# Will this change to a Trainium2 kernel pass its check?

The kernel runs 3 model parts in a row (fnetl, yuan, dsdec) on the 8 cores of one Trainium2 chip. It is written with Tile and Bass and kept as a source tree under src/, which a build step joins into one file. The check builds it, runs it in the instruction-level simulator with the race detector on, and compares the outputs with a reference. The source before the change passes.

## The change

~~~diff
--- a/src/dsdec/plan.py
+++ b/src/dsdec/plan.py
@@ -8,7 +8,7 @@
 def bufs():
     def b(name, shape, dtype, born, dies, landing=False, on=""):
         return Buf("d." + name, shape, dtype, STEP[born], STEP[dies], landing, on)
-    late = ("att", "sum"), ("o", "mlp"), ("o", "query")
+    late = ("mlp", "mlp"), ("mlp", "query"), ("mlp", "query")
     cache = []
     for i, (load, turn) in enumerate(late):
         cache += [
@@ -19,10 +19,10 @@
         ]
     return cache + [
         b("wq", (P, 16, HEADS * 192), BF16, "att", "query"),
-        b("wkv", (P, 16, KV), BF16, "sum", "query"),
-        b("uk", (P, CC, HEADS * P), BF16, "att", "sum"),
-        b("ukT", (P, HEADS, LAT), BF16, "sum", "query"),
-        b("uv", (P, CC, HEADS * P), BF16, "sum", "mix"),
+        b("wkv", (P, 16, KV), BF16, "att", "query"),
+        b("uk", (P, CC, HEADS * P), BF16, "att", "mlp"),
+        b("ukT", (P, HEADS, LAT), BF16, "mlp", "query"),
+        b("uv", (P, CC, HEADS * P), BF16, "mlp", "mix"),
         b("turner", (P, P), BF16, "norm1", "query"),
         b("wo", (P, HEADS, 2048), BF16, "mix", "mix"),
         b("wgu", (P, 16, 2, 2 * HALF), BF16, "attend", "end"),
@@ -77,11 +77,10 @@
         return lambda t, ins: pieces(t[:], tiles(ins["dsdec_" + name][:, :]))
     load("uk", heads("w_uk"), "att")
     load("wq", whole("w_q"), "att")
-    cache(0, "att")
-    cache(1, "o")
-    load("wkv", whole("w_kv"), "sum")
-    load("uv", heads("w_uv"), "sum")
-    cache(2, "o")
+    load("wkv", whole("w_kv"), "att")
+    for b in range(SEQS):
+        cache(b, "mlp")
+    load("uv", heads("w_uv"), "mlp")
     load("wgu", lambda t, ins: gate_up_parts(t, ins["dsdec_w_gate"], ins["dsdec_w_up"]), "attend")
     load("wo", whole("w_o"), "mix")
     for u in range(2):
--- a/src/schedule.py
+++ b/src/schedule.py
@@ -3,7 +3,7 @@
 from src.common import exchange, order, setup, vectors
 from src.common.kit import Kit
 from src.common.steps import STEP
-from src.common.types import ACT
+from src.common.types import ACT, BF16
 from src.dsdec import attend as dsdec_attend
 from src.dsdec import cache, finish, newtoken, query
 from src.dsdec import plan as dsdec_plan
@@ -72,7 +72,6 @@
     attend.last_scores(k, 0)
     scored = attend.bulk_scores(k, (4, 5))
     attend.last_mix(k, (1, 2))
-    k.stream.pump(STEP["att"])
     order.run(attend.bulk_softmax(k, scored))
     k.nc.scalar.preload_act_table(ACT.Silu)
     k.warm(1.5)
@@ -81,27 +80,28 @@
     order.run(bulk_o.project(k, FILL))
     norm2.added(k, "even", parts)
     norm2.normed(k, "even")
-    k.stream.pump(STEP["o"])
     k.warm(2)
     bulk_o.attended(k, (4, 5, 6))
-    k.stream.pump(STEP["sum"])
-    k.stream.pump(STEP["mlp"])
+    k.stream.gate(k.sb["y.x2T"][:1, 0, :16].bitcast(BF16))
+    k.stream.pump(STEP["att"])
     k.warm(2)
     thin_path.gate_up(k, (0, 1))
+    k.stream.gate(k.sb["y.s"][64:65, :32])
+    k.stream.pump(STEP["mlp"])
     k.warm(1)
     thin_path.down(k, (2, 3))
     order.run(cache.turn_up_keys(k, FILL))
-    order.run(cache.turn_cache(k, 0, FILL))
-    thin_path.finish(k, (0, 1))
     k.filler.add("norms", bulk_mlp.token_norms(k, (4, 5)))
     k.filler.add("gate_up", bulk_mlp.gate_up(k, FILL))
-    k.filler.fill(3)
+    k.filler.fill(6)
+    thin_path.finish(k, (0, 1))
+    k.filler.fill(6)
 def dsdec(k):
     query.run(k, (0, 1, 2, 3))
     for par in ("odd", "even"):
         norm2.store(k, par)
-    order.run(cache.turn_cache(k, 1, FILL))
-    order.run(cache.turn_cache(k, 2, FILL))
+    for b in range(3):
+        order.run(cache.turn_cache(k, b, FILL))
     norm2.output(k)
     k.filler.finish("gate_up")
     k.stream.pump(STEP["attend"])
~~~

## Review

The diff moves stream pumps in src/schedule.py, adds k.stream.gate calls and moves cache turns and filler work. This look asks how the full current schedule orders these steps around the changed hunks.

~~~text
$ cat -n src/schedule.py | sed -n '40,119p'
40	    vectors.columns(k)
41	    norm1.fold(k, 2)
42	    vectors.run(k)
43	    norm1.residual(k)
44	    prepare.masks(k)
45	    prepare.swap(k)
46	    cache.pads(k)
47	    cache.rotation(k)
48	    order.run(mlp.up(k, "odd", (0, 1, 2, 3)))
49	    k.stream.gate(k.sb["f.hT.odd"][:1, 0, :32])
50	    k.stream.pump(STEP["norm1"])
51	    order.run(mlp.down(k, "odd", (0, 1, 2, 3)))
52	    order.run(mlp.up(k, "even", FILL))
53	    fold = prepare.fold(k)
54	    order.run(itertools.islice(fold, prepare.ON_DVE))
55	    norm2.added(k, "odd", norm2.sums(k, "odd", (0, 1)))
56	    norm2.normed(k, "odd")
57	    k.filler.add("down.even", mlp.down(k, "even", FILL, send=False))
58	    k.filler.fill(3.5)
59	    handover.send(k, (2, 3))
60	    order.run(fold)
61	    handover.send_residual(k, 0)
62	    k.filler.finish("down.even")
63	    prepare.tables(k, 1)
64	    k.warm(1.5)
65	def yuan(k):
66	    qkv.begin(k)
67	    for j in range(3):
68	        mlp.scatter(k, "even", j)
69	    qkv.run(k)
70	    k.stream.gate(k.sb["y.plain"][:1, 0, :32])
71	    k.stream.pump(STEP["qkv"])
72	    attend.last_scores(k, 0)
73	    scored = attend.bulk_scores(k, (4, 5))
74	    attend.last_mix(k, (1, 2))
75	    k.stream.pump(STEP["att"])
76	    order.run(attend.bulk_softmax(k, scored))
77	    k.nc.scalar.preload_act_table(ACT.Silu)
78	    k.warm(1.5)
79	    order.run(attend.bulk_mix(k, scored, (6, 7, 4, 5)))
80	    parts = norm2.sums(k, "even", (2, 3))
81	    order.run(bulk_o.project(k, FILL))
82	    norm2.added(k, "even", parts)
83	    norm2.normed(k, "even")
84	    k.stream.pump(STEP["o"])
85	    k.warm(2)
86	    bulk_o.attended(k, (4, 5, 6))
87	    k.stream.pump(STEP["sum"])
88	    k.stream.pump(STEP["mlp"])
89	    k.warm(2)
90	    thin_path.gate_up(k, (0, 1))
91	    k.warm(1)
92	    thin_path.down(k, (2, 3))
93	    order.run(cache.turn_up_keys(k, FILL))
94	    order.run(cache.turn_cache(k, 0, FILL))
95	    thin_path.finish(k, (0, 1))
96	    k.filler.add("norms", bulk_mlp.token_norms(k, (4, 5)))
97	    k.filler.add("gate_up", bulk_mlp.gate_up(k, FILL))
98	    k.filler.fill(3)
99	def dsdec(k):
100	    query.run(k, (0, 1, 2, 3))
101	    for par in ("odd", "even"):
102	        norm2.store(k, par)
103	    order.run(cache.turn_cache(k, 1, FILL))
104	    order.run(cache.turn_cache(k, 2, FILL))
105	    norm2.output(k)
106	    k.filler.finish("gate_up")
107	    k.stream.pump(STEP["attend"])
108	    newtoken.run(k, 3)
109	    dsdec_attend.queries(k, 0)
110	    scored = dsdec_attend.scores(k, 1)
111	    k.filler.add("down", bulk_mlp.down(k, FILL))
112	    k.filler.fill(1.5)
113	    total = dsdec_attend.soften(k, *scored)
114	    dsdec_attend.flip(k, (0, 3))
115	    dsdec_attend.mix(k, total, 1)
116	    k.stream.pump(STEP["mix"])
117	    k.filler.fill(3.5)
118	    finish.mixed(k, (0, 2, 3))
119	    finish.project(k, 1)
~~~

The schedule shows turn_cache 0 before thin_path.finish now, and all three after query.run in the change; filler grows from 3 to 6 plus 6. This look asks, from the diff's plan hunk, what lifetimes and load steps the cache buffers have.

~~~text
$ cat -n src/dsdec/plan.py | sed -n '1,80p'
1	from src.common.arena import Buf
2	from src.common.steps import STEP
3	from src.common.stream import Load, down_parts, gate_up_parts, pieces, tiles
4	from src.common.types import BF16, CORES, F32, P
5	from src.dsdec.config import CC, HALF, HEADS, KV, LAT, PAD, ROT, ROW, S, SEQS, SI
6	BLOCKS = 3
7	ROWS = SEQS * PAD
8	def bufs():
9	    def b(name, shape, dtype, born, dies, landing=False, on=""):
10	        return Buf("d." + name, shape, dtype, STEP[born], STEP[dies], landing, on)
11	    late = ("att", "sum"), ("o", "mlp"), ("o", "query")
12	    cache = []
13	    for i, (load, turn) in enumerate(late):
14	        cache += [
15	            b(f"lat{i}", (P, SI, LAT), BF16, load, "attend"),
16	            b(f"rot{i}", (P, SI, ROT), BF16, load, turn),
17	            b(f"latT{i}", (P, CC, S), BF16, turn, "attend"),
18	            b(f"rotT{i}", (ROT, S), BF16, turn, "attend"),
19	        ]
20	    return cache + [
21	        b("wq", (P, 16, HEADS * 192), BF16, "att", "query"),
22	        b("wkv", (P, 16, KV), BF16, "sum", "query"),
23	        b("uk", (P, CC, HEADS * P), BF16, "att", "sum"),
24	        b("ukT", (P, HEADS, LAT), BF16, "sum", "query"),
25	        b("uv", (P, CC, HEADS * P), BF16, "sum", "mix"),
26	        b("turner", (P, P), BF16, "norm1", "query"),
27	        b("wo", (P, HEADS, 2048), BF16, "mix", "mix"),
28	        b("wgu", (P, 16, 2, 2 * HALF), BF16, "attend", "end"),
29	        b("wd0", (P, BLOCKS, 2048), BF16, "mix", "end"),
30	        b("wd1", (P, BLOCKS, 2048), BF16, "mix", "end"),
31	        b("gc", (SEQS, LAT), BF16, "start", "attend"),
32	        b("cs", (SEQS, 2, 32), BF16, "start", "attend"),
33	        b("xg", (P, 2, 32), BF16, "gate", "end"),
34	        b("sqt", (P, 2, 32), BF16, "gate", "end"),
35	        b("row", (1, 32), F32, "gate", "end"),
36	        b("junk", (SEQS, LAT), BF16, "attend", "attend"),
37	        b("small", (P, 16), F32, "query", "end"),
38	        b("qn", (P, P), BF16, "query", "query"),
39	        b("kvn", (P, KV), BF16, "query", "query"),
40	        b("qT", (P, 96), BF16, "query", "query"),
41	        b("qsrc", (32, HEADS, ROW), BF16, "query", "attend"),
42	        b("qrow", (SEQS * 16, ROW), BF16, "start", "attend", True),
43	        b("kvrow", (SEQS, CORES, KV), BF16, "start", "attend", True),
44	        b("newrow", (SEQS, ROW), BF16, "attend", "attend"),
45	        b("kr", (SEQS, 2, 2, 32), F32, "attend", "attend"),
46	        b("newT", (P, CC + 1, 4), BF16, "attend", "attend"),
47	        b("qT5", (P, CC + 1, SEQS, PAD), BF16, "norm1", "attend"),
48	        b("own", (ROWS, SEQS), F32, "norm1", "attend"),
49	        b("p", (ROWS, S), BF16, "attend", "attend"),
50	        b("pT", (P, SI, ROWS), BF16, "attend", "attend"),
51	        b("pown", (ROWS, 4), BF16, "attend", "attend"),
52	        b("pnT", (SEQS, ROWS), BF16, "attend", "attend"),
53	        b("crow", (ROWS, LAT), BF16, "attend", "mix"),
54	        b("drow", (SEQS * 16, LAT), BF16, "start", "mix", True),
55	        b("cT", (P, CC, SEQS * 16), BF16, "mix", "mix"),
56	        b("mixT", (P, HEADS, 32), BF16, "norm1", "mix"),
57	        b("part", (P, 512), BF16, "mix", "end"),
58	        b("x2", (P, 2, 32), F32, "gate", "end"),
59	        b("s", (P, HALF), BF16, "last", "end"),
60	        b("hid", (P, HALF), BF16, "last", "end"),
61	        b("hidT", (P, BLOCKS, 64), BF16, "last", "end"),
62	        b("y", (P, 2, 32), BF16, "last", "end"),
63	        b("rows", (32, 256), BF16, "last", "end"),
64	        b("all", (24, CORES, 256), BF16, "start", "end", True),
65	    ]
66	def loads():
67	    out = []
68	    def load(buf, parts, step):
69	        out.append(Load("d." + buf, parts, STEP[step]))
70	    def cache(b, step):
71	        for name in ("lat", "rot"):
72	            past = f"dsdec_{name}_past"
73	            load(f"{name}{b}", lambda t, ins, past=past: pieces(t[:], tiles(ins[past][b])), step)
74	    def heads(name):
75	        return lambda t, ins: pieces(t[:], ins["dsdec_" + name][:, :, :].rearrange("(k p) h e -> p k (h e)", p=P))
76	    def whole(name):
77	        return lambda t, ins: pieces(t[:], tiles(ins["dsdec_" + name][:, :]))
78	    load("uk", heads("w_uk"), "att")
79	    load("wq", whole("w_q"), "att")
80	    cache(0, "att")
~~~

The diff adds two k.stream.gate calls, which read y.x2T and y.s, and pumps att and mlp behind them, without the pumps of o and sum. This look asks where the gate, pump, filler fill, the FILL bank tuple and those two tiles are defined.

~~~text
$ grep -rnE 'def gate|def pump|def fill|FILL =|"x2T"|y\.x2T|y\.s"|b\("s"|"y\." \+|class Stream|class Filler|STEP =|STEPS|def warm' src
src/schedule.py:14:FILL = (4, 5, 6, 7)
src/common/kit.py:11:    def warm(self, us, bank=7):
src/common/stream.py:27:def gate_up_parts(t, gate, up, kts=slice(0, 16)):
src/common/stream.py:36:class Stream:
src/common/stream.py:40:    def gate(self, result):
src/common/stream.py:42:    def pump(self, step, window=WINDOW):
src/common/order.py:2:class Filler:
src/common/order.py:7:    def fill(self, us):
src/common/steps.py:2:STEP = {name: i for i, name in enumerate(ORDER)}
src/common/thin_mlp.py:5:def gate_up(k, shared, w, half, bank):
src/dsdec/plan.py:59:        b("s", (P, HALF), BF16, "last", "end"),
src/dsdec/finish.py:30:def gate_up(k, banks):
src/yuan/bulk_mlp.py:22:def gate_up(k, banks):
src/yuan/bulk_mlp.py:23:    nc, x, r2, gs, hb = (k.nc, *(k.sb["y." + s] for s in ("xall", "r2", "gs", "hb")))
src/yuan/bulk_mlp.py:53:        nc.vector.tensor_tensor(y1T[:, m, :BULK], ps[:, :], k.sb["y.x2T"][:, m, :BULK], op=ALU.add)
src/yuan/thin_path.py:4:def gate_up(k, banks):
src/yuan/thin_path.py:9:    thin_mlp.hidden(k, ps, HALF, rstd, sb["y.s"], sb["y.hid"])
src/yuan/thin_path.py:16:    k.nc.vector.tensor_tensor(y1, thin.own_sum(k, banks[0]), k.sb["y.x2T"][:, :, BULK:], op=ALU.add)
src/yuan/plan.py:9:        return Buf("y." + name, shape, dtype, STEP[born], STEP[dies], landing, on)
src/yuan/plan.py:41:        b("s", (P, HALF), BF16, "mlp", "mlp"),
src/yuan/plan.py:48:        b("x2T", (P, 2, T), F32, "sum", "end"),
src/yuan/plan.py:67:        out.append(Load("y." + buf, parts, STEP[step]))
src/yuan/bulk_o.py:20:    nc, x2T, x2g, sq = k.nc, k.sb["y.x2T"], k.sb["y.x2g"], k.sb["y.sq"]
~~~

The plan shows lat and rot 0 at att, 1 and 2 at o, and x2T born at sum, y.s at mlp. The grep pointed to src/common/stream.py lines 36 to 42. How does gate order a load, how are queue entries waited for, and does pump issue everything up to a step?

~~~text
$ cat -n src/common/stream.py | sed -n '1,75p'
1	from dataclasses import dataclass
2	RING = 24
3	WINDOW = 12
4	DMA = 16
5	PIECE = 704
6	PART = 96 * 1024
7	def cut(dst, src, axis, most):
8	    n = dst.shape[axis]
9	    cuts = -(-n // most)
10	    out = []
11	    for c in range(cuts):
12	        part = (slice(None),) * axis + (slice(c * n // cuts, (c + 1) * n // cuts),)
13	        out.append((dst[part], src[part]))
14	    return out
15	def pieces(dst, src):
16	    out = []
17	    for d, s in cut(dst, src, 2, PIECE):
18	        row = d.shape[2] * 2
19	        out += cut(d, s, 1, max(1, PART // (8 * row)))
20	    return out
21	def tiles(ap):
22	    return ap.rearrange("(k p) n -> p k n", p=128)
23	def down_parts(t, w, half, u):
24	    full = w[u * half : u * half + 256, :].rearrange("(b p) n -> p b n", p=128)
25	    rest = w[u * half + 256 : (u + 1) * half, :].unsqueeze(1)
26	    return pieces(t[:, :2, :], full) + pieces(t[: half - 256, 2:3, :], rest)
27	def gate_up_parts(t, gate, up, kts=slice(0, 16)):
28	    rows = slice(kts.start * 128, kts.stop * 128)
29	    both = [(t[:, : kts.stop - kts.start, i, :], tiles(w[rows, :])) for i, w in enumerate((gate, up))]
30	    return [part for dst, src in both for part in pieces(dst, src)]
31	@dataclass
32	class Load:
33	    buf: str
34	    parts: object
35	    step: int
36	class Stream:
37	    def __init__(self, kit, loads):
38	        self.kit, self.loads, self.turn = kit, list(loads), 0
39	        self.ring = [kit.tc.alloc_semaphore(f"stream{i}") for i in range(RING)]
40	    def gate(self, result):
41	        self.kit.nc.sync.dma_start(out=self.kit.sb["gate"][:, : result.shape[1]], in_=result)
42	    def pump(self, step, window=WINDOW):
43	        kit, parts = self.kit, []
44	        while self.loads and self.loads[0].step <= step:
45	            load = self.loads.pop(0)
46	            tile = kit.sb[load.buf]
47	            parts += [(tile, dst, src) for dst, src in load.parts(tile, kit.ins)]
48	        while parts:
49	            now, parts = parts[:RING], parts[RING:]
50	            self.section(now, window)
51	    def section(self, parts, window):
52	        sync, done, sems = self.kit.nc.sync, {}, []
53	        with self.kit.tc.tile_critical(name=f"stream_{self.turn}", done=done):
54	            for tile, dst, src in parts:
55	                sems.append(self.ring[self.turn % RING])
56	                self.turn += 1
57	                if len(sems) > window:
58	                    sync.wait_ge(sems[-1 - window], DMA)
59	                sync.dma_start(out=dst, in_=src).then_inc(sems[-1], DMA)
60	                done[(sems[-1], DMA)] = [tile]
~~~

Stream.gate is a sync-queue DMA from a result into tile gate, and pump issues loads from the head of the list until one has a later step, in sections of at most 24 pieces. The new gate reads y.s row 64. Does thin_mlp write that row, columns 0 to 31?

~~~text
$ grep -rnE '.*' src/common/thin_mlp.py
1:from src.common import thin
2:from src.common.types import ACT, ALU, GROUP, GROUPS, P
3:def blocks(half):
4:    return [(b, min(P, half - b)) for b in range(0, half, P)]
5:def gate_up(k, shared, w, half, bank):
6:    ps = k.ps.take(bank)
7:    thin.project(k, ps, shared, lambda kt: [w(kt)[:, g // 2, (g % 2) * half : (g % 2 + 1) * half] for g in range(GROUPS)])
8:    return ps
9:def hidden(k, ps, half, rstd, s, hid):
10:    low, high = slice(0, 64), slice(64, P)
11:    k.nc.scalar.activation(s[high, :half], ps[low, :half], ACT.Silu, scale=rstd[low])
12:    k.nc.vector.scalar_tensor_tensor(hid[high, :half], ps[high, :half], rstd[high], s[high, :half], op0=ALU.mult, op1=ALU.mult)
13:def turn_hidden(k, hid, hidT, half, bank):
14:    ps = k.ps.flip((bank,), cols=3 * 64)
15:    for b, (at, n) in enumerate(blocks(half)):
16:        k.nc.tensor.transpose(ps[:n, b * 64 : (b + 1) * 64], hid[64:P, at : at + n], k.ident[64:P, 64:P])
17:    full = 2 * 64
18:    k.nc.vector.tensor_copy(hidT[:, 0:2, :].rearrange("p b r -> p (b r)"), ps[:, :full])
19:    tail = blocks(half)[-1][1]
20:    k.nc.vector.tensor_copy(hidT[:tail, 2, :], ps[:tail, full:])
21:def down(k, hidT, w, half, bank):
22:    ps = k.ps.take(bank)
23:    parts = [(u, b, n) for u in range(2) for b, (_, n) in enumerate(blocks(half))]
24:    for u, b, n in parts:
25:        for g in range(GROUPS):
26:            k.nc.tensor.matmul(
27:                thin.group(ps, g)[:, :],
28:                hidT[:n, b, u * GROUP : (u + 1) * GROUP],
29:                thin.sums_columns(w(u)[:n, b, :], g),
30:                start=(u, b, n) == parts[0],
31:                stop=(u, b, n) == parts[-1],
32:            )
33:    return ps
~~~

hidden writes y.s rows 64 to 127, so the gate reads written bytes. Hazards named: arena overlap from new lifetimes; loads issued at wrong step; PSUM banks shared with the longer filler; a sync queue wait cycle. Which Yuan tiles carry steps sum, mlp and att?

~~~text
$ cat -n src/yuan/plan.py | sed -n '7,85p'
7	def bufs():
8	    def b(name, shape, dtype, born, dies, landing=False, on=""):
9	        return Buf("y." + name, shape, dtype, STEP[born], STEP[dies], landing, on)
10	    return [
11	        b("w3", (P, 3, DK, 256), BF16, "norm1", "qkv"),
12	        b("whigh", (P, 3, DK, 256), BF16, "norm1", "over"),
13	        b("tmp", (P, 2, 2, 3, 256), F32, "down", "over"),
14	        b("gain", (P, 2, DK), F32, "down", "over"),
15	        b("cs", (P, 3, 2, P), BF16, "norm1", "over"),
16	        b("csT", (P, 2, T), F32, "over", "qkv"),
17	        b("ga", (P, 2, DK), BF16, "norm1", "over"),
18	        b("swap", (P, P), BF16, "norm1", "qkv"),
19	        b("rope", (P, 3, T), F32, "qkv", "o"),
20	        b("plain", (P, 2, T), BF16, "qkv", "qkv"),
21	        b("turned", (P, 2, 2, T), F32, "qkv", "qkv"),
22	        b("in", (P, CORES, SLOT // 2), F32, "start", "qkv", True),
23	        b("vin", (P, DK, T), BF16, "qkv", "qkv"),
24	        b("qT", (P, HEADS, T), BF16, "qkv", "o"),
25	        b("kT", (P, HEADS, T), BF16, "qkv", "o"),
26	        b("v", (P, 3, HEADS * P), BF16, "qkv", "o"),
27	        b("mask", (P, P + 64), BF16, "norm1", "o"),
28	        b("p", (P, 2, T), F32, "att", "o"),
29	        b("pn", (P, 5, T), BF16, "att", "o"),
30	        b("pT", (P, 2, 4 * P), BF16, "att", "o"),
31	        b("stat", (P, 16), F32, "att", "o"),
32	        b("mixT", (P, HEADS, T), BF16, "att", "o"),
33	        b("wo", (P, HEADS, 2048), BF16, "qkv", "o"),
34	        b("wgu", (P, 2 * DK, 2, 2 * HALF), BF16, "qkv", "query"),
35	        b("wd", (P, 2, BLOCKS, 2048), BF16, "qkv", "gate"),
36	        b("small", (P, 2), F32, "mlp", "mlp"),
37	        b("part", (P, 512), BF16, "mlp", "query"),
38	        b("xg", (P, 2, 32), BF16, "mlp", "query"),
39	        b("sqt", (P, 2, 32), BF16, "mlp", "query"),
40	        b("row", (1, 32), F32, "mlp", "query"),
41	        b("s", (P, HALF), BF16, "mlp", "mlp"),
42	        b("hid", (P, HALF), BF16, "mlp", "mlp"),
43	        b("hidT", (P, BLOCKS, 64), BF16, "mlp", "mlp"),
44	        b("resT", (P, 2, CORES, 40), BF16, "start", "sum", True),
45	        b("partb", (P, 16, T), BF16, "o", "sum"),
46	        b("partd", (P, 2, CORES, BULK), BF16, "attend", "end"),
47	        b("recvb", (P, CORES, 2, T), BF16, "start", "sum", on="land.bulk1"),
48	        b("x2T", (P, 2, T), F32, "sum", "end"),
49	        b("x2g", (P, 2, T), BF16, "sum", "mlp"),
50	        b("sq", (P, 2, T), BF16, "sum", "sum"),
51	        b("ssrow", (1, T), F32, "sum", "mlp"),
52	        b("ss", (CORES, T), F32, "start", "query", True),
53	        b("xall", (P, CORES, 2, T), BF16, "start", "query", on="land.bulk0"),
54	        b("tok", (P, 4), F32, "mlp", "query"),
55	        b("diag", (P, 3, P), F32, "mlp", "query"),
56	        b("r2", (P, BULK), F32, "mlp", "query"),
57	        b("gs", (P, 2, 2, BULK), BF16, "mlp", "query"),
58	        b("hb", (P, 2 * BLOCKS, BULK), BF16, "mlp", "gate"),
59	        b("recvd", (P, 2, CORES, BULK), BF16, "start", "end", on="land.bulk1"),
60	        b("y1T", (P, 2, T), BF16, "mlp", "end"),
61	        b("rows", (P, 3, 256), BF16, "end", "end"),
62	        b("out", (P, 3, CORES, 256), BF16, "start", "end", on="land.bulk0"),
63	    ]
64	def loads():
65	    out = []
66	    def load(buf, parts, step="norm1"):
67	        out.append(Load("y." + buf, parts, STEP[step]))
68	    def qkv(half):
69	        rows = slice(half * DK * P, (half + 1) * DK * P)
70	        return lambda t, ins: [
71	            part for i, n in enumerate(("w_q", "w_k", "w_v")) for part in pieces(t[:, i], by_eight(ins["yuan_" + n][rows, :]))
72	        ]
73	    def by_eight(ap):
74	        return ap.rearrange("(p k) n -> p k n", k=DK)
75	    def gains(t, ins):
76	        return [(t[:], ins["yuan_g_a"][:].rearrange("(half p k) -> p half k", half=2, k=DK))]
77	    def rotary(t, ins):
78	        tables = [(i, ins["yuan_" + n]) for i, n in enumerate(("cos", "sin"))]
79	        full = [(t[:, :2, i, :64], table[: 2 * P, :].rearrange("(t p) f -> p t f", p=P)) for i, table in tables]
80	        return full + [(t[: T - 2 * P, 2, i, :64], table[2 * P :, :]) for i, table in tables]
81	    load("ga", gains)
82	    load("w3", qkv(0))
83	    load("whigh", qkv(1))
84	    load("cs", rotary)
85	    load("wo", lambda t, ins: pieces(t[:], tiles(ins["yuan_w_o"][:, :])), "qkv")
~~~

The Yuan plan has x2T from sum, gs, r2 and xall until query, hb until gate. A hazard: rot0 now dies at mlp, while schedule turns cache 0 after query.run. How does the arena place buffers and what does it do after a buffer's last step?

~~~text
$ grep -rnE '.*' src/common/arena.py
1:import math
2:import random
3:from dataclasses import dataclass
4:from concourse import mybir
5:SBUF_BYTES = 212_800
6:ALIGN = 64
7:@dataclass
8:class Buf:
9:    name: str
10:    shape: tuple
11:    dtype: object
12:    born: int
13:    dies: int
14:    landing: bool = False
15:    on: str = ""
16:    at: int = 0
17:    offset: int = -1
18:    @property
19:    def bytes(self):
20:        n = mybir.dt.size(self.dtype)
21:        for d in self.shape[1:]:
22:            n *= d
23:        return -(-n // ALIGN) * ALIGN
24:def fit(bufs):
25:    taken, top = [0] * (max(b.dies for b in bufs) + 1), 0
26:    for b in bufs:
27:        life, n = range(b.born, b.dies + 1), b.bytes // ALIGN
28:        busy = 0
29:        for step in life:
30:            busy |= taken[step]
31:        free, have = ~busy & (1 << 2 * SBUF_BYTES // ALIGN) - 1, 1
32:        while have < n:
33:            shift = min(have, n - have)
34:            free &= free >> shift
35:            have += shift
36:        at = (free & -free).bit_length() - 1
37:        b.offset = at * ALIGN
38:        for step in life:
39:            taken[step] |= (1 << n) - 1 << at
40:        top = max(top, b.offset + b.bytes)
(78 lines in all)
~~~

fit places by size, by birth and death step and in the given order, and does not see the schedule, so the short life of rot0 lets later births share its bytes. The file has 78 lines. What do lines 41 to 78 do with the tensors: are they tiles over one tensor, and who checks the top?

~~~text
$ cat -n src/common/arena.py | sed -n '41,78p'
41	    return top
42	def place(bufs):
43	    order = sorted((b for b in bufs if not b.on), key=lambda b: (-math.sqrt(b.bytes) * (b.dies - b.born + 2), b.name))
44	    best, dice = fit(order), random.Random(1)
45	    for _ in range(12_000):
46	        if best <= SBUF_BYTES:
47	            break
48	        high = [i for i, b in enumerate(order) if b.offset + b.bytes > SBUF_BYTES]
49	        at = dice.choice(high) if high and dice.random() < 0.7 else dice.randrange(len(order))
50	        to = dice.randrange(at + 1) if dice.random() < 0.8 else dice.randrange(len(order))
51	        changed = order[:]
52	        changed.insert(to, changed.pop(at))
53	        used = fit(changed)
54	        if used <= best:
55	            best, order = used, changed
56	        else:
57	            fit(order)
58	    assert best <= SBUF_BYTES, f"the buffers do not fit: {best} bytes at best"
59	    return {b.name: b for b in bufs}
60	class Arena:
61	    def __init__(self, pool, bufs):
62	        self.pool, self.plan, self.live = pool, place(bufs), {}
63	    def open(self, name):
64	        if name not in self.live:
65	            b = self.plan[name]
66	            self.live[name] = self.view(b) if b.on else self.pool.tile(list(b.shape), b.dtype, name=name, tag=name, offset=b.offset)
67	        return self.live[name]
68	    def view(self, b):
69	        base, n = self.open(b.on), 1
70	        for d in b.shape[1:]:
71	            n *= d
72	        flat = base[: b.shape[0], b.at : b.at + n]
73	        names = [f"d{i}" for i in range(1, len(b.shape))]
74	        sizes = dict(zip(names[1:], b.shape[2:]))
75	        return flat.rearrange(f"p ({' '.join(names)}) -> p {' '.join(names)}", **sizes)
76	    __getitem__ = open
77	    def landings(self):
78	        return [self.open(b.name)[:] for b in self.plan.values() if b.landing]
~~~

Where does turn_cache read rot0 and lat0 and write latT0 and rotT0, and through which banks does it go, given that the diff moves it behind query.run with FILL banks while the filler holds gate_up?

~~~text
$ cat -n src/dsdec/cache.py | sed -n '1,50p'
1	from src.common.types import ALU, AXIS_X, P
2	from src.dsdec.config import CC, FIRST, HEADS, LAT, PAD, ROT, SEQS, SI
3	def turn_cache(k, b, banks):
4	    nc, lat, rot = k.nc, k.sb[f"d.lat{b}"], k.sb[f"d.rot{b}"]
5	    for c in range(CC):
6	        ps = k.ps.flip(banks)
7	        for i in range(SI):
8	            nc.tensor.transpose(ps[:, i * P : (i + 1) * P], lat[:, i, c * P : (c + 1) * P], k.ident[:])
9	        k.evac(k.sb[f"d.latT{b}"][:, c, :], ps[:, :])
10	        yield 0.6
11	    ps = k.ps.flip(banks)
12	    for i in range(SI):
13	        nc.tensor.transpose(ps[:ROT, i * P : (i + 1) * P], rot[:, i, :], k.ident[:])
14	    k.evac(k.sb[f"d.rotT{b}"][:, :], ps[:ROT, :])
15	    yield 0.6
16	def turn_up_keys(k, banks):
17	    for h in range(HEADS):
18	        ps = k.ps.flip(banks, cols=LAT)
19	        for c in range(CC):
20	            k.nc.tensor.transpose(ps[:, c * P : (c + 1) * P], k.sb["d.uk"][:, c, h * P : (h + 1) * P], k.ident[:])
21	        k.evac(k.sb["d.ukT"][:, h, :], ps[:, :])
22	        yield 0.3
23	def rotation(k):
24	    nc, turner = k.nc, k.sb["d.turner"]
25	    cos, sin = k.cols["dsdec_cos"], k.cols["dsdec_sin"]
26	    nc.vector.tensor_scalar_mul(turner[:], k.ident[:], cos)
27	    new = turner[:].rearrange("p (h two f) -> p h two f", h=HEADS, two=2)
28	    one = k.ident[:].rearrange("p (h two f) -> p h two f", h=HEADS, two=2)
29	    for to in range(2):
30	        nc.vector.scalar_tensor_tensor(new[:, :, to, :], one[:, :, 1 - to, :], sin, new[:, :, to, :], op0=ALU.mult, op1=ALU.add)
31	def pads(k):
32	    nc = k.nc
33	    nc.gpsimd.memset(k.sb["d.qT5"][:], 0.0)
34	    nc.gpsimd.memset(k.sb["d.mixT"][:, :, :FIRST], 0.0)
35	    own = k.sb["d.own"]
36	    rows = SEQS * PAD
37	    nc.vector.tensor_reduce(
38	        out=own[:], in_=k.ident[:rows, :rows].rearrange("p (b h) -> p b h", h=PAD), axis=AXIS_X, op=ALU.add
39	    )
~~~

SBUF tiles without on= are pool tiles at fixed offsets, and turn_cache takes each PSUM tile by flip from the FILL banks. The diff also runs more filler steps from bulk_mlp.gate_up before query.run. Which banks does gate_up hold over a yield, and which tiles does it open?

~~~text
$ cat -n src/yuan/bulk_mlp.py | sed -n '1,60p'
1	from src.common import norms
2	from src.common.thin_mlp import blocks
3	from src.common.types import ACT, ALU, CORES, P
4	from src.yuan.bulk_o import own_sum
5	from src.yuan.config import BULK, EPS, HALF, TILES
6	PARTS = [(u, b, at, n) for u in range(2) for b, (at, n) in enumerate(blocks(HALF))]
7	NORM_TILES = [(at, min(P, BULK - at)) for at in range(0, BULK, P)]
8	def token_norms(k, banks):
9	    nc, r2, ss, tok, diag = k.nc, k.sb["y.r2"], k.sb["y.ss"], k.sb["y.tok"], k.sb["y.diag"]
10	    ps = k.ps.take(banks[0], cols=8)
11	    for i, (at, n) in enumerate(NORM_TILES):
12	        nc.tensor.matmul(ps[:n, i : i + 1], ss[:, at : at + n], k.sb["mean_of"][:, :1], start=True, stop=True)
13	    for i, (at, n) in enumerate(NORM_TILES):
14	        norms.rsqrt(k, tok[:n, i : i + 1], ps[:n, i : i + 1], EPS)
15	        nc.vector.tensor_scalar_mul(diag[:n, i, :n], k.ident[:n, :n], tok[:n, i : i + 1])
16	    yield 0.2
17	    ps = k.ps.take(banks[1], cols=BULK)
18	    for i, (at, n) in enumerate(NORM_TILES):
19	        nc.tensor.matmul(ps[:, at : at + n], k.sb["ones"][:n, :], diag[:n, i, :n], start=True, stop=True)
20	    nc.vector.tensor_copy(r2[:], ps[:, :])
21	    yield 0.8
22	def gate_up(k, banks):
23	    nc, x, r2, gs, hb = (k.nc, *(k.sb["y." + s] for s in ("xall", "r2", "gs", "hb")))
24	    for i, (u, b, at, n) in enumerate(PARTS):
25	        w, both, col = k.sb["y.wgu"], [], u * HALF + at
26	        for which in range(2):
27	            ps = k.ps.next(banks, cols=BULK)
28	            for kt in range(16):
29	                nc.tensor.matmul(ps[:n, :], w[:, kt, which, col : col + n], x[:, kt // 2, kt % 2, :BULK], start=kt == 0, stop=kt == 15)
30	                if kt == 7:
31	                    yield 1.1
32	            scaled = gs[:n, i % 2, which, :]
33	            nc.vector.tensor_tensor(scaled, ps[:n, :], r2[:n, :], op=ALU.mult)
34	            both.append(scaled)
35	            yield 1.1
36	        nc.scalar.activation(both[0], both[0], ACT.Silu)
37	        nc.vector.tensor_tensor(hb[:n, i, :], both[0], both[1], op=ALU.mult)
38	def down(k, banks):
39	    nc, wd, hb, part = k.nc, k.sb["y.wd"], k.sb["y.hb"], k.sb["y.partd"]
40	    for m in range(2):
41	        for owner in range(CORES):
42	            ps, at = k.ps.next(banks, cols=BULK), (2 * owner + m) * P
43	            for i, (u, b, _, n) in enumerate(PARTS):
44	                nc.tensor.matmul(ps[:, :], wd[:n, u, b, at : at + P], hb[:n, i, :], start=i == 0, stop=i == len(PARTS) - 1)
45	            k.evac(part[:, m, owner, :], ps[:, :])
46	            yield 0.9
47	        k.ex.scatter(k.sb["y.recvd"][:, m], part[:, m], "R p S t -> S p R t")
48	def output(k, banks):
49	    nc, y1T, rows, out = k.nc, k.sb["y.y1T"], k.sb["y.rows"], k.sb["y.out"]
50	    flips = [k.ps.flip((bank,), cols=256) for bank in banks[1:]]
51	    for m in range(2):
52	        ps = own_sum(k, k.sb["y.recvd"][:, m], banks[0])
53	        nc.vector.tensor_tensor(y1T[:, m, :BULK], ps[:, :], k.sb["y.x2T"][:, m, :BULK], op=ALU.add)
54	        yield 1.0
55	        for ps, (at, n) in zip(flips, TILES):
56	            nc.tensor.transpose(ps[:n, m * P : (m + 1) * P], y1T[:, m, at : at + n], k.ident[:])
57	    for tile, (ps, (at, n)) in enumerate(zip(flips, TILES)):
58	        k.evac(rows[:n, tile, :], ps[:n, :])
59	        k.ex.gather(out[:n, tile], rows[:n, tile, :], "R q d -> S q R d")
60	        nc.sync.dma_start(out=k.outs[1][at : at + n, :].rearrange("q (r d) -> q r d", r=8), in_=out[:n, tile])
~~~

gate_up yields at kt 7 with its accumulating bank from k.ps.next on FILL still unfinished, and turn_cache flips through the same FILL banks; a sharp hazard. Does common/banks.py, where ps.take, next and flip are likely set, skip a bank still in use?

~~~text
$ cat -n src/common/banks.py | sed -n '1,40p'
1	from src.common.types import BANK, BF16, F32, P
2	class Banks:
3	    def __init__(self, pool):
4	        self.pool, self.serial, self.turns = pool, 0, {}
5	    def take(self, bank, cols=512, dtype=F32, rows=P, banks=1):
6	        assert cols * (4 if dtype == F32 else 2) <= BANK * banks
7	        self.serial += 1
8	        name = f"ps{bank}_{self.serial}"
9	        return self.pool.tile([rows, cols], dtype, name=name, tag=name, offset=bank * BANK)
10	    def ring(self, *banks):
11	        turn = self.turns[banks] = self.turns.get(banks, -1) + 1
12	        return banks[turn % len(banks)]
13	    def next(self, banks, **kw):
14	        return self.take(self.ring(*banks), **kw)
15	    def flip(self, banks, cols=1024, rows=P):
16	        return self.take(self.ring(*banks), cols=cols, dtype=BF16, rows=rows)
~~~

Banks.ring is a blind rotation and skips no held bank, so a flip can take a bank whose gate_up sum is half done. Where does Filler.fill stop within a part?

~~~text
$ grep -rnE 'filler\.|def (fill|add|finish|run)\(self|^        +.*(self\.(work|jobs|queue|left|debt|todo|tasks|spent|pending)|next\()|while (us|self|spent|done|left)|us [-+]=|order\.run' src/common/order.py
4:        self.jobs, self.done = deque(), set()
5:    def add(self, name, job):
6:        self.jobs.append((name, job))
7:    def fill(self, us):
8:        while us > 0 and self.jobs:
9:            name, job = self.jobs[0]
11:                us -= next(job)
14:                self.jobs.popleft()
15:    def finish(self, name):
25:            if next(job, None) is None:
~~~

The grep showed fill subtracting each yielded time from a local budget, with no carry. From 6 the first fill makes 5 gate_up yields, the second 6; 11 is odd, so a bank is held half summed. Does the check stop on that wait? query.run was not read, and the SBUF offsets were not computed.

## Verdict

1. The change moves turn_cache 0 behind query.run and replaces fill(3) by two fill(6) calls.
2. Before: order.py 7-11 loops while the budget is positive. fill(3) spends 0.2 and 0.8 in token_norms, then 1.1 twice. gate_up yields at kt 7 and after the scaling read (bulk_mlp.py 30-35), so two yields end on a finished bank.
3. Now: 6 - 1.0 leaves 5.0, which takes 5 yields; the next 6 takes 6 yields (5.5 spent leaves 0.5). Eleven is odd: the sixth PSUM tile stops at kt 7, unfinished.
4. turn_cache then runs three times to its end, flipping through FILL (4, 5, 6, 7). Banks.ring (banks.py 10-12) rotates blindly, so within four flips the held bank is taken. The new tile waits for the release of the old one, whose remaining matmuls and vector read come later in the program, behind the transposes on the tensor engine. This is likely a cycle.
5. Gate reads: y.s row 64 is written by thin_mlp.hidden line 11, which closes that read. The rows of x2T were not read.
6. Open: rot0 dies at mlp but is read after query.run, so a query buffer may share its bytes (arena.py 24-39); the offsets were not computed. The semaphore ring reuse and any fill inside query.run are also open. The held bank weighs most: deadlock.

Forecast: deadlock.

## The check

~~~text
tile_stack_fnetl_yuan_dsdec.py: 38 modules, 1629 lines
E   concourse.bass_interp.DeadlockException: Deadlock detected!
E   Tile ps5_120_1612 (needed by I-1613, InstMatmult from src/dsdec/cache.py:8) is waiting for a slot of tag 'ps5_120' (without tag= or offset=, a tile's tag is its name) of pool 'banks' (bufs=1); live tiles on the bytes of that tag's free slots: ps5_110_1473.
E   Tile d.wgu_1864 (needed by I-2477, InstRemoteWaitInc from src/common/stream.py:53) is waiting for a slot of tag 'd.wgu' (without tag= or offset=, a tile's tag is its name) of pool 'arena' (bufs=1); live tiles on the bytes of that tag's free slots: y.wgu_892.
E   If tiles on the same bytes must be live at the same time, give one of them other bytes, for example with offset= or a larger ring window.
Core 0 deadlocked waiting for tile slot ps5_120_1612 (space=PSUM, bytes=262144, tag=Some("ps5_120_banks_98")) in I-1613
Core 0 deadlocked waiting for tile slot d.wgu_1864 (space=SB, bytes=5603328, tag=Some("d.wgu_arena_95")) in I-2477
(cores stuck: [0]; every core's waits and its program are in check.log)
1 failed
~~~

## Finding the cause

The run names ps5_120, needed by cache.py:8, waiting on live ps5_110: the held FILL bank. To choose a fill amount that ends on an even number of gate_up yields, do other fill calls over src step the filler before the cache turns?

~~~text
$ grep -rnE 'filler|FILL' src
src/schedule.py:14:FILL = (4, 5, 6, 7)
src/schedule.py:20:        k.bass, k.filler = bass, order.Filler()
src/schedule.py:52:    order.run(mlp.up(k, "even", FILL))
src/schedule.py:57:    k.filler.add("down.even", mlp.down(k, "even", FILL, send=False))
src/schedule.py:58:    k.filler.fill(3.5)
src/schedule.py:62:    k.filler.finish("down.even")
src/schedule.py:80:    order.run(bulk_o.project(k, FILL))
src/schedule.py:93:    order.run(cache.turn_up_keys(k, FILL))
src/schedule.py:94:    k.filler.add("norms", bulk_mlp.token_norms(k, (4, 5)))
src/schedule.py:95:    k.filler.add("gate_up", bulk_mlp.gate_up(k, FILL))
src/schedule.py:96:    k.filler.fill(6)
src/schedule.py:98:    k.filler.fill(6)
src/schedule.py:104:        order.run(cache.turn_cache(k, b, FILL))
src/schedule.py:106:    k.filler.finish("gate_up")
src/schedule.py:111:    k.filler.add("down", bulk_mlp.down(k, FILL))
src/schedule.py:112:    k.filler.fill(1.5)
src/schedule.py:117:    k.filler.fill(3.5)
src/schedule.py:120:    k.filler.fill(5)
src/schedule.py:122:    k.filler.finish("down")
~~~

Does check.log show what the waiting instructions around ps5_110 are?

~~~text
$ grep -rnE 'ps5_110|ps5_120|ps4_119|ps6_121' check.log
5419:Core 0 deadlocked waiting for tile slot ps5_120_1612 (space=PSUM, bytes=262144, tag=Some("ps5_120_banks_98")) in instruction I-1613
5636:E   Tile ps5_120_1612 (needed by I-1613, InstMatmult from src/dsdec/cache.py:8) is waiting for a slot of tag 'ps5_120' (without tag= or offset=, a tile's tag is its name) of pool 'banks' (bufs=1); live tiles on the bytes of that tag's free slots: ps5_110_1473.
~~~

The greps showed that only schedule.py lines 96 and 98 step gate_up ahead of the cache turns; lines 58 and 62 serve down.even. Does an even number of gate_up yields before the turns remove the wait?

The message names ps5_120, needed by the transpose at src/dsdec/cache.py:8, waiting for live ps5_110. The first fill(6) in src/schedule.py spends 0.2 and 0.8 on token_norms and 5 times 1.1 on gate_up; the second spends 6 times 1.1. After 11 yields gate_up stands at kt 7 of its sixth PSUM tile, ps5_110. The three turn_cache calls then rotate over banks 4 to 7, and Banks.ring gives bank 5 again. Its first transpose waits for ps5_110, whose last matmuls come only with filler.finish at line 106, later on the tensor engine, with the vector read behind them. Before, fill(3) made two yields and left no half-summed bank. The hunk with two fill(6) calls set it off. d.wgu waiting for y.wgu likely follows from it.

~~~diff
--- a/src/schedule.py
+++ b/src/schedule.py
@@ -95,7 +95,7 @@
     k.filler.add("gate_up", bulk_mlp.gate_up(k, FILL))
     k.filler.fill(6)
     thin_path.finish(k, (0, 1))
-    k.filler.fill(6)
+    k.filler.fill(5)
 def dsdec(k):
     query.run(k, (0, 1, 2, 3))
     for par in ("odd", "even"):
~~~

The second fill makes 5 yields of 1.1, so gate_up stands at 10 yields, behind the vector read of its fifth PSUM tile, and no FILL bank is held over the cache turns. Both slot waits likely vanish and the check likely passes.

~~~text
tile_stack_fnetl_yuan_dsdec.py: 38 modules, 1629 lines
Relative error of output 0 in the simulator: 2.918e-03
Relative error of output 1 in the simulator: 5.866e-03
Relative error of output 2 in the simulator: 6.559e-03
1 passed
~~~

## Why

The two fill(6) calls in src/schedule.py advance gate_up in src/yuan/bulk_mlp.py by five and then six yields. The eleventh yield falls at kt 7, with ps5_110 half summed. The turn_cache calls then rotate over the same banks 4 to 7, and Banks.ring skips no held bank, so a transpose at src/dsdec/cache.py:8 needs ps5_120 on the bytes of live ps5_110, whose remaining matmuls are issued later, at filler.finish. Tile's scheduler reported this deadlock at the build. Changing the second call to fill(5) was the sole edit, and the check passed; the d.wgu wait was gone too. In these runs, cache turns between the fills and filler.finish passed when gate_up had paused behind a finished sum, after two yields before the change and ten in the fix, and deadlocked with a half-summed bank after eleven.

Read before the verdict: src/schedule.py:40-119, src/dsdec/plan.py:1-80, src/common/stream.py:1-75, src/yuan/plan.py:7-85, src/common/arena.py:41-78, src/dsdec/cache.py:1-50, src/yuan/bulk_mlp.py:1-60, src/common/banks.py:1-40.
